# Will this change to a Trainium2 kernel pass its check?

The kernel runs 3 model parts in a row (gemma1b, dsv2, olmo1) on the 8 cores of one Trainium2 chip. It is written with Tile and Bass and kept as a source tree under src/, which a build step joins into one file. The check builds it, runs it in the instruction-level simulator with the race detector on, and compares the outputs with a reference. The source before the change passes.

## The change

~~~diff
--- a/src/schedule.py
+++ b/src/schedule.py
@@ -96,7 +96,7 @@
     with Round(tc, [g.sumsa[:], d.hall0[:], d.hall1[:], d.latall[:]]) as r:
         r.scatter(0, g.parta[:])
         d_layer.pack(env, d)
-        g_ffn.lift_piece(env, g, 0, 4)
+        g_ffn.lift_piece(env, g, 0, 6)
         nc.scalar.preload_act_table_set(LOG_EXP)
         g_fold.run(env, g, second=False)
         stream.gate()
@@ -108,13 +108,13 @@
         d_latent.run(env, d)
         r.gather(3, d.lat[:])
         nc.scalar.preload_act_table_set(GELU)
-        g_ffn.lift_piece(env, g, 4, 7)
-        nc.scalar.preload_act_table_set(LOG_EXP)
+        g_ffn.lift_piece(env, g, 6, 7)
         d_keys.pack(env, d)
         d_queries.run(env, d)
         stream.gate()
         stream.batch(*lifts)
         d_keys.run(env, d)
+    nc.scalar.preload_act_table_set(LOG_EXP)
     d_scores.run(env, d)
     d_mix.run(env, d)
 def dsv2_out(env, d, g, o):
@@ -123,9 +123,7 @@
         g_ffn.lower_piece(env, g, 0, 9)
         r.scatter(3, g.partb[:])
         d_attn_out.run(env, d)
-        env.stream.gate()
         d_ffn.prepare_lower(env, d)
-        env.stream.batch(d_layer.lower_loads(env, d)[0])
         r.gather(1, d.h0[:])
         r.gather(2, d.h1[:])
         g_fold.run(env, g, second=True)
@@ -133,7 +131,7 @@
     d_ffn.pack(env, d)
     d_ffn.lift(env, d)
     env.stream.gate()
-    env.stream.batch(*d_layer.lower_loads(env, d)[1:])
+    env.stream.batch(*d_layer.lower_loads(env, d))
     env.stream.batch(*o_layer.loads(env, o)["k"])
     d_ffn.pack_more(env, d)
     d_ffn.lift_piece(env, d, 0, 1)
~~~

## Review

The diff shows lift_piece split 4 to 6, the LOG_EXP preload moved behind the Round's end, and one gate with its lower_loads batch dropped from dsv2_out. Where are lift_piece, lower_loads, gate, batch and lower_piece defined?

~~~text
$ grep -rnE 'lift_piece|lower_loads|prepare_lower|lower_piece|def (gate|batch|run|pack|pack_more)\b|preload_act_table_set|class Round|class Stream' src
src/olmo1/mix.py:4:def run(env, m):
src/olmo1/cache.py:3:def run(env, m, chunk, banks=(0, 1, 2)):
src/olmo1/token.py:3:def run(env, m):
src/olmo1/entry.py:4:def run(env, m, x):
src/gemma1b/mix.py:4:def run(env, m):
src/gemma1b/queries.py:4:def run(env, m):
src/gemma1b/layer.py:9:def lower_loads(env, m):
src/gemma1b/fold.py:4:def run(env, m, second):
src/gemma1b/ffn.py:27:def lift_piece(env, m, first, last):
src/gemma1b/ffn.py:31:def lower_piece(env, m, first, last):
src/gemma1b/scores.py:5:def run(env, m):
src/gemma1b/attn_out.py:4:def run(env, m):
src/gemma1b/attn_out.py:38:        nc.scalar.preload_act_table_set(GELU)
src/gemma1b/entry.py:28:def run(env, m):
src/gemma1b/keys.py:4:def run(env, m):
src/schedule.py:36:def run(tc, ins, outs, stack):
src/schedule.py:87:    stream.run(g_layer.lower_loads(env, g))
src/schedule.py:99:        g_ffn.lift_piece(env, g, 0, 4)
src/schedule.py:100:        nc.scalar.preload_act_table_set(LOG_EXP)
src/schedule.py:110:        nc.scalar.preload_act_table_set(GELU)
src/schedule.py:111:        g_ffn.lift_piece(env, g, 4, 7)
src/schedule.py:112:        nc.scalar.preload_act_table_set(LOG_EXP)
src/schedule.py:123:        g_ffn.lower_piece(env, g, 0, 9)
src/schedule.py:127:        d_ffn.prepare_lower(env, d)
src/schedule.py:128:        env.stream.batch(d_layer.lower_loads(env, d)[0])
src/schedule.py:136:    env.stream.batch(*d_layer.lower_loads(env, d)[1:])
src/schedule.py:139:    d_ffn.lift_piece(env, d, 0, 1)
src/schedule.py:147:        d_ffn.lift_piece(env, d, 1, 3)
src/schedule.py:148:        nc.scalar.preload_act_table_set(LOG_EXP)
src/schedule.py:161:        nc.scalar.preload_act_table_set(SILU)
src/schedule.py:164:            d_ffn.lift_piece(env, d, tile, tile + 1)
src/schedule.py:165:        nc.scalar.preload_act_table_set(LOG_EXP)
src/schedule.py:169:        d_ffn.lower_piece(env, d, 0, 8)
src/schedule.py:173:        d_ffn.lower_piece(env, d, 8, 16)
src/common/stream.py:1:class Stream:
src/common/stream.py:10:    def gate(self, ahead=False):
src/common/stream.py:12:    def batch(self, *loads):
src/common/stream.py:22:    def run(self, batches):
src/common/setup.py:27:    nc.scalar.preload_act_table_set(LOG_EXP)
src/common/exchange.py:4:class Round:
(56 lines in all)
~~~

The grep pointed to src/common/stream.py for gate, batch and run, and src/gemma1b/ffn.py line 27 for lift_piece. How does gate order the loads, and what does batch issue on which queue?

~~~text
$ cat -n src/common/stream.py | sed -n '1,60p'
1	class Stream:
2	    DEPTH = 8
3	    def __init__(self, tc):
4	        self.tc, self.turn = tc, 0
5	        self.sems = [tc.alloc_semaphore(f"stream{i}") for i in range(self.DEPTH)]
6	        self.pace, self.ticks, self.need = tc.alloc_semaphore("pace"), 0, 0
7	    def tick(self):
8	        self.tc.nc.tensor.nop().then_inc(self.pace, 1)
9	        self.ticks += 1
10	    def gate(self, ahead=False):
11	        self.need = self.ticks + ahead
12	    def batch(self, *loads):
13	        sem = self.sems[self.turn % self.DEPTH]
14	        tensors = list({id(load[0]): load[0] for load in loads}.values())
15	        with self.tc.tile_critical(name=f"load{self.turn}", done={(sem, 16 * len(loads)): [t[:] for t in tensors]}):
16	            if self.need:
17	                self.tc.nc.sync.wait_ge(self.pace, self.need)
18	                self.need = 0
19	            for tensor, source, *dst in loads:
20	                self.tc.nc.sync.dma_start(dst[0] if dst else tensor[:], source).then_inc(sem, 16)
21	        self.turn += 1
22	    def run(self, batches):
23	        for loads in batches:
24	            self.batch(*loads)
25	def pieces(tensor, source, cuts, dst=None):
26	    dst = tensor[:] if dst is None else dst
27	    edges = [0, *cuts, source.shape[1]]
28	    return [(tensor, source[:, a:z, :], dst[:, a:z, :]) for a, z in zip(edges, edges[1:])]
~~~

Which tiles and banks do lift_piece and lower_piece of src/gemma1b/ffn.py touch?

~~~text
$ cat -n src/gemma1b/ffn.py | sed -n '1,70p'
1	from src.common import ffn
2	from src.common.consts import ACT
3	from src.gemma1b.config import FIRST, HIDDEN_TILES, OWN, SPLIT, TILES
4	TILES_ROWS = [(i, rows) for i, (_, rows) in enumerate(HIDDEN_TILES)]
5	AT = [at for at, _ in HIDDEN_TILES]
6	ROWS = [rows for _, rows in HIDDEN_TILES]
7	def _lift(nc, s, m, banks, tiles, hid, a, z, split=0, tick=None):
8	    return ffn.lift(
9	        nc, s, banks, tiles, TILES,
10	        lambda i, k: m.gate[:, k, AT[i] : AT[i] + ROWS[i]],
11	        lambda i, k: m.up[:, k, AT[i] : AT[i] + ROWS[i]],
12	        lambda k: m.hall0[:, :, k, a:z] if k < SPLIT else m.hall1[:, :, k - SPLIT, a:z],
13	        ACT.Gelu_apprx_tanh, lambda i: m.act[:, i, :], lambda i: hid[: ROWS[i], i, :], 8 * (z - a), split, tick,
14	    )
15	def _lower(nc, s, m, banks, outs, hid, part, ready, columns):
16	    ffn.lower(
17	        nc, s, banks, outs, len(ROWS),
18	        lambda n, k: m.down[: ROWS[k], k, 128 * n : 128 * n + 128],
19	        lambda k: hid[: ROWS[k], k, :], ready,
20	        lambda n: part[:, :, n, :], columns, lambda bank: bank.rearrange("p (c t) -> p c t", c=8),
21	    )
22	def first(env, m):
23	    nc, b = env.nc, env.banks
24	    with env.lanes.section("gemma.ffn", [m.hall0, m.hall1, m.gate, m.up, m.down, m.act, m.hida, m.parta, *b[:7]]) as s:
25	        ready = _lift(nc, s, m, b[0:6], TILES_ROWS, m.hida, 0, FIRST, SPLIT, env.stream.tick)
26	        _lower(nc, s, m, b[3:7], range(TILES), m.hida, m.parta, ready, 8 * FIRST)
27	def lift_piece(env, m, first, last):
28	    nc, lanes, b = env.nc, env.lanes, env.banks
29	    with lanes.section("gemma.lift", [m.hall0, m.hall1, m.gate, m.up, m.act, m.hidb, *b[: min(3, last - first)]]) as s:
30	        _lift(nc, s, m, b[0:3], TILES_ROWS[first:last], m.hidb, FIRST, OWN)
31	def lower_piece(env, m, first, last):
32	    nc, lanes, b = env.nc, env.lanes, env.banks
33	    with lanes.section("gemma.lower", [m.hidb, m.down, m.partb, *b[3 : 3 + min(3, last - first)]]) as s:
34	        _lower(nc, s, m, b[3:6], range(first, last), m.hidb, m.partb, (), 8 * (OWN - FIRST))
~~~

Stream.gate, called without ahead, makes the next batch's sync queue wait on pace at the ticks so far, and batch rotates 8 semaphores by turn; lift_piece reads gate and up and writes hidb with banks 0 to 2. The change drops one batch, which shifts the semaphore rotation, and moves the lower load. What files stand in src for the dsv2 layer, the arena and the ffn?

~~~text
$ wc -l src/*
    1 src/NAME
  206 src/build.py
   22 src/common/arena.py
   38 src/common/consts.py
   11 src/common/env.py
   39 src/common/exchange.py
   58 src/common/ffn.py
   33 src/common/heads.py
   17 src/common/leave.py
   17 src/common/norms.py
   37 src/common/order.py
  119 src/common/setup.py
   24 src/common/softmax.py
   28 src/common/stream.py
   19 src/common/tables.py
   27 src/dsv2/attn_out.py
    8 src/dsv2/config.py
   20 src/dsv2/entry.py
   57 src/dsv2/ffn.py
   16 src/dsv2/fold.py
   34 src/dsv2/keys.py
   25 src/dsv2/latent.py
   21 src/dsv2/layer.py
   26 src/dsv2/mix.py
   12 src/dsv2/output.py
   56 src/dsv2/plan.py
   30 src/dsv2/queries.py
   22 src/dsv2/scores.py
   43 src/gemma1b/attn_out.py
    9 src/gemma1b/config.py
   42 src/gemma1b/entry.py
   34 src/gemma1b/ffn.py
   26 src/gemma1b/fold.py
   25 src/gemma1b/keys.py
   14 src/gemma1b/layer.py
   22 src/gemma1b/mix.py
   11 src/gemma1b/output.py
   54 src/gemma1b/plan.py
   22 src/gemma1b/queries.py
   31 src/gemma1b/scores.py
   17 src/main.py
   23 src/olmo1/cache.py
    9 src/olmo1/config.py
   24 src/olmo1/entry.py
   11 src/olmo1/layer.py
   22 src/olmo1/mix.py
   26 src/olmo1/output.py
   35 src/olmo1/plan.py
   40 src/olmo1/scores.py
   31 src/olmo1/token.py
  187 src/schedule.py
 1781 total
~~~

The listing showed src/dsv2/layer.py with 21 lines and src/dsv2/plan.py with 56 lines. How many loads does lower_loads of src/dsv2/layer.py return, of which shape is each item, and does the unsliced unpacking in the change fit batch?

~~~text
$ cat -n src/dsv2/layer.py | sed -n '1,21p'
1	from src.common.stream import pieces
2	def rows(env, name):
3	    return env.ins["dsv2_" + name].rearrange("(k p) n -> p k n", p=128)
4	def attention_loads(env, m):
5	    loads = {name: (w, rows(env, name)) for w, name in ((m.wkv, "w_kv"), (m.wq, "w_q"), (m.lift, "w_lift"))}
6	    loads["w_o"] = pieces(m.wo, rows(env, "w_o"), (1,))
7	    return loads
8	def pack(env, m):
9	    nc = env.nc
10	    with env.lanes.section("dsv2.pack", [m.wq, m.wkv, m.wqr, m.wkr]) as s:
11	        kv = m.wkv[:, :, 512:576].unsqueeze(2).to_broadcast([128, 16, 2, 64])
12	        s.pool.up(nc.gpsimd.tensor_copy(m.wkr[:].rearrange("p k (r e) -> p k r e", r=2), kv))
13	        q = m.wq[:].rearrange("p k (h e) -> p k h e", h=2)[:, :, :, 128:192]
14	        s.pool.up(nc.gpsimd.tensor_copy(m.wqr[:].rearrange("p k (h e) -> p k h e", h=2), q))
15	def lift_loads(env, m):
16	    body = lambda t: t[:, : 16 * 684].rearrange("p (k n) -> p k n", k=16)
17	    return [*pieces(m.gate, rows(env, "w_gate"), (4, 8, 12), body(m.gate)), (m.up, rows(env, "w_up"), body(m.up))]
18	def lower_loads(env, m):
19	    down = env.ins["dsv2_w_down"]
20	    body = down[:640, :].rearrange("(k p) n -> p k n", p=128)
21	    return [*pieces(m.down, body, (2,), m.down[:, :5, :]), (m.down, down[640:, :], m.down[:44, 5, :])]
~~~

The layer returns three loads of m.down, two pieces and the 44-row rest, as a flat list, so batch(*list) gets three loads. Where does src/dsv2/plan.py place gate, up, down, lat, hall and the rest?

~~~text
$ cat -n src/dsv2/plan.py | sed -n '1,56p'
1	from src.common.arena import BF16, F32, WEIGHT as W, WORK as A
2	TABLE = {
3	    "wkv": (W + 69312, [128, 16, 576], BF16),
4	    "wq": (W + 87744, [128, 16, 384], BF16),
5	    "wqr": (W + 100032, [128, 16, 128], BF16),
6	    "lift": (W + 104128, [128, 4, 512], BF16),
7	    "wo": (W + 108224, [128, 2, 2048], BF16),
8	    "gate": (W + 116416, [128, 11040], BF16),
9	    "up": (W, [128, 11040], BF16),
10	    "down": (W + 22080, [128, 6, 2048], BF16),
11	    "wkr": (A + 25152, [128, 16, 128], BF16),
12	    "hall0": (W + 138496, [128, 8, 8, 32], BF16),
13	    "hall1": (W + 142592, [128, 8, 8, 32], BF16),
14	    "xg": (A + 13280, [128, 16, 32], F32),
15	    "sq": (A + 15328, [128, 16, 32], BF16),
16	    "lv": (A + 13280, [128, 4, 256], BF16),
17	    "h0": (A + 16352, [128, 8, 32], BF16),
18	    "h1": (A + 16864, [128, 8, 32], BF16),
19	    "rs": (A + 17376, [128, 32], F32),
20	    "lat": (A + 17504, [128, 5, 32], BF16),
21	    "latg": (A + 17824, [128, 4, 32], F32),
22	    "lsq": (A + 18336, [128, 4, 32], BF16),
23	    "lrs": (A + 18592, [128, 32], F32),
24	    "mix": (A + 18720, [128, 2, 256], BF16),
25	    "latall": (A + 29920, [128, 8, 5, 32], BF16),
26	    "q": (A + 32480, [128, 3, 256], BF16),
27	    "kn": (A + 34016, [128, 2, 256], BF16),
28	    "kr": (A + 35040, [128, 2, 256], BF16),
29	    "v": (A + 36064, [128, 2, 256], BF16),
30	    "t": (A + 47008, [128, 2, 256], F32),
31	    "sm": (W + 146688, [128, 4, 256], F32),
32	    "st": (A + 53888, [128, 16], F32),
33	    "p": (W + 138496, [128, 4, 256], BF16),
34	    "inv": (W + 140544, [128, 2, 256], F32),
35	    "pt": (W + 144640, [128, 2, 2, 256], BF16),
36	    "part": (A + 37088, [128, 8, 16, 32], BF16),
37	    "sums": (A + 22848, [128, 8, 16, 32], BF16),
38	    "x1": (A + 32480, [128, 16, 32], F32),
39	    "hall20": (A + 3328, [128, 8, 8, 32], BF16),
40	    "hall21": (A + 7424, [128, 8, 8, 32], BF16),
41	    "ha0": (A + 17504, [128, 8, 48], BF16),
42	    "ha1": (A + 18272, [128, 8, 48], BF16),
43	    "hb": (A + 37088, [128, 16, 208], BF16),
44	    "act": (A + 34560, [128, 3, 208], F32),
45	    "hida": (A + 19744, [128, 6, 48], BF16),
46	    "hidb": (A, [128, 6, 208], BF16),
47	    "parta": (A + 23232, [128, 8, 16, 6], BF16),
48	    "sumsa": (A + 24768, [128, 8, 16, 6], BF16),
49	    "partb0": (A + 37920, [128, 8, 8, 26], BF16),
50	    "partb1": (A + 41248, [128, 8, 8, 26], BF16),
51	    "sumsb0": (A + 44576, [128, 8, 8, 26], BF16),
52	    "sumsb1": (A + 47904, [128, 8, 8, 26], BF16),
53	    "y1t": (A + 51232, [128, 16, 32], BF16),
54	    "nat0": (A + 23232, [128, 1024], BF16),
55	    "nat1": (A + 20736, [128, 1024], BF16),
56	}
~~~

The table places dsv2 up at W to W+22080, gate at W+116416 to W+138496, and down at W+22080 to W+46656, byte offsets checked against the shapes. Where does src/gemma1b/plan.py place gate, up, down, hidb, act, and the partial sums?

~~~text
$ cat -n src/gemma1b/plan.py | sed -n '1,54p'
1	from src.common.arena import BF16, F32, WEIGHT as W, WORK as A
2	TABLE = {
3	    "wk": (W, [128, 9, 256], BF16),
4	    "wv": (W + 4608, [128, 9, 256], BF16),
5	    "wq": (W + 9216, [128, 9, 256], BF16),
6	    "wo": (W + 13824, [128, 2, 1152], BF16),
7	    "gate": (W + 22080, [128, 9, 864], BF16),
8	    "up": (W + 37632, [128, 9, 864], BF16),
9	    "down": (W + 53184, [128, 7, 1152], BF16),
10	    "xo": (A, [128, 1152], BF16),
11	    "xt": (A + 2304, [128, 9, 48], F32),
12	    "sq": (A + 4032, [128, 9, 48], BF16),
13	    "xg": (A + 4896, [128, 9, 48], F32),
14	    "rs": (A + 49600, [128, 48], F32),
15	    "kprod": (A + 6624, [128, 4, 48], F32),
16	    "ksq": (A + 7392, [128, 2, 48], BF16),
17	    "krs": (A + 7584, [128, 48], F32),
18	    "kvo": (A + 7776, [128, 4, 48], BF16),
19	    "kvall": (A + 8160, [128, 8, 4, 48], BF16),
20	    "hmine": (A + 11232, [128, 8, 9, 24], BF16),
21	    "hq": (A + 39712, [128, 8, 9, 24], BF16),
22	    "vt": (A + 47008, [128, 2, 384], BF16),
23	    "v": (A + 43168, [128, 3, 256], BF16),
24	    "qprod": (A + 15168, [128, 4, 192], F32),
25	    "qsq": (A + 18240, [128, 2, 192], BF16),
26	    "qrs": (A + 19008, [128, 192], F32),
27	    "qt": (A + 19776, [128, 2, 192], BF16),
28	    "sm": (A + 20544, [128, 2, 384], F32),
29	    "p": (A + 23616, [128, 2, 384], BF16),
30	    "inv": (A + 25152, [128, 192], F32),
31	    "qraw": (A + 25920, [128, 2, 192], F32),
32	    "kraw": (A + 27456, [128, 2, 48], F32),
33	    "pt": (A + 28224, [128, 3, 192], BF16),
34	    "st": (A + 29376, [128, 16], F32),
35	    "mix": (A + 29440, [128, 2, 192], BF16),
36	    "yhead": (A + 15168, [128, 8, 9, 24], BF16),
37	    "ysums": (A + 49792, [128, 8, 9, 24], BF16),
38	    "t": (A + 30208, [128, 9, 48], F32),
39	    "h20": (A + 31936, [128, 5, 48], BF16),
40	    "h21": (A + 32416, [128, 4, 48], BF16),
41	    "x1": (A + 45280, [128, 9, 48], F32),
42	    "hall0": (A + 32800, [128, 8, 5, 48], BF16),
43	    "hall1": (A + 36640, [128, 8, 4, 48], BF16),
44	    "act": (A, [128, 3, 256], F32),
45	    "hida": (A + 3072, [128, 7, 256], BF16),
46	    "hidb": (A + 52096, [128, 7, 128], BF16),
47	    "parta": (A + 6912, [128, 8, 9, 32], BF16),
48	    "partb": (A, [128, 8, 9, 16], BF16),
49	    "sumsa": (A + 20544, [128, 8, 9, 32], BF16),
50	    "sumsb": (A + 49792, [128, 8, 9, 16], BF16),
51	    "fold": (A + 11520, [128, 9, 32], F32),
52	    "fsq": (A + 12672, [128, 9, 32], BF16),
53	    "nat": (A + 26304, [128, 1152], BF16),
54	}
~~~

Gemma gate and up lie at W+22080 to W+53184, under dsv2 down at W+22080 to W+46656, so the lower load must follow the last lift_piece. What does d_ffn.prepare_lower write in src/dsv2/ffn.py, and which ticks stand in lift and pack?

~~~text
$ cat -n src/dsv2/ffn.py | sed -n '1,57p'
1	from src.common import ffn
2	from src.common.consts import ACT
3	from src.dsv2.config import FIRST, HIDDEN_ROWS, OWN, SPLIT, TILES
4	TILES_ROWS = list(enumerate(HIDDEN_ROWS))
5	def prepare(env, m):
6	    for t in (m.gate, m.up):
7	        env.nc.gpsimd.memset(t[:, 16 * 684 :], 0.0)
8	def prepare_lower(env, m):
9	    env.nc.gpsimd.memset(m.down[:, 5, :], 0.0)
10	def _lift(nc, s, m, banks, tiles, hid, moving, columns, split=0, tick=None):
11	    return ffn.lift(
12	        nc, s, banks, tiles, TILES,
13	        lambda i, k: m.gate[:, 684 * k + 128 * i : 684 * k + 128 * i + 128],
14	        lambda i, k: m.up[:, 684 * k + 128 * i : 684 * k + 128 * i + 128],
15	        moving,
16	        ACT.Silu, lambda i: m.act[:, i, :], lambda i: hid[: HIDDEN_ROWS[i], i, :], columns, split, tick,
17	    )
18	def _lower(nc, s, m, banks, outs, hid, out, ready, columns):
19	    ffn.lower(
20	        nc, s, banks, outs, 6,
21	        lambda n, k: m.down[:, k, 128 * n : 128 * n + 128],
22	        lambda k: hid[:, k, :], ready,
23	        out, columns, lambda bank: bank.rearrange("p (c t) -> p c t", c=8),
24	    )
25	def lift(env, m):
26	    nc, b = env.nc, env.banks
27	    with env.lanes.section("dsv2.lift", [m.ha0, m.ha1, m.gate, m.up, m.act, m.hida, m.hidb, *b[:6]]) as s:
28	        nc.vector.memset(m.hida[:, 5, :], 0.0)
29	        clear = s.dve.up(nc.vector.memset(m.hidb[:, 5, :], 0.0))
30	        nc.vector.wait_ge(s.dve.sem, clear)
31	        moving = lambda k: (m.ha0, m.ha1)[k // SPLIT][:, k % SPLIT, :]
32	        _lift(nc, s, m, b[0:6], TILES_ROWS, m.hida, moving, 8 * FIRST, SPLIT, env.stream.tick)
33	def lower(env, m):
34	    nc, b = env.nc, env.banks
35	    with env.lanes.section("dsv2.lower", [m.hida, m.down, m.parta, *b[3:7]]) as s:
36	        _lower(nc, s, m, b[3:7], range(TILES), m.hida, lambda n: m.parta[:, :, n, :], (), 8 * FIRST)
37	def pack(env, m):
38	    nc = env.nc
39	    for hall, out in ((m.hall20, m.ha0), (m.hall21, m.ha1)):
40	        with env.lanes.section("dsv2.pack", [hall, out]) as s:
41	            s.dve.up(nc.vector.tensor_copy(out[:].rearrange("p n (c t) -> p c n t", c=8), hall[:, :, :, :FIRST]))
42	def pack_more(env, m):
43	    nc = env.nc
44	    with env.lanes.section("dsv2.pack_more", [m.hall20, m.hall21, m.hb]) as s:
45	        for i, hall in enumerate((m.hall20, m.hall21)):
46	            dst = m.hb[:, SPLIT * i : SPLIT * i + SPLIT, :].rearrange("p n (c t) -> p c n t", c=8)
47	            s.dve.up(nc.vector.tensor_copy(dst, hall[:, :, :, FIRST:]))
48	def lift_piece(env, m, first, last):
49	    nc, b = env.nc, env.banks
50	    with env.lanes.section("dsv2.lift", [m.hb, m.gate, m.up, m.act, m.hidb, *b[5 : 5 + min(3, last - first)]]) as s:
51	        _lift(nc, s, m, b[5:8], TILES_ROWS[first:last], m.hidb, lambda k: m.hb[:, k, :], 8 * (OWN - FIRST))
52	def lower_piece(env, m, first, last):
53	    nc, b = env.nc, env.banks
54	    half = first // SPLIT
55	    part = (m.partb0, m.partb1)[half]
56	    with env.lanes.section("dsv2.lower", [m.hidb, m.down, part, *b[5 : 5 + min(3, last - first)]]) as s:
57	        _lower(nc, s, m, b[5:8], range(first, last), m.hidb, lambda n: part[:, :, n - SPLIT * half, :], (), 8 * (OWN - FIRST))
~~~

The memset in prepare_lower covers row 5 of m.down on gpsimd, before the loads in both versions; lift passes stream.tick. The hazards are the memset against the load, gemma up and gate read by the last piece, and the shifted semaphore turns. How does common ffn.lift order its banks, act slots and ticks?

~~~text
$ cat -n src/common/ffn.py | sed -n '1,58p'
1	from src.common.consts import ALU
2	def lift(nc, s, banks, tiles, depth, gate, up, moving, act_fn, act, hidden, columns, split=0, tick=None):
3	    pe, sc, dve = s.pe, s.act, s.dve
4	    ring, counts, fulls = 3 if split else len(banks), [], {}
5	    def products(bank, at, w, m, ks):
6	        for k in ks:
7	            last = nc.tensor.matmul(bank[: w(m, k).shape[-1], at : at + columns], w(m, k), moving(k), start=k == 0, stop=k == depth - 1)
8	        return last
9	    if split:
10	        for ks in (range(split), range(split, depth)):
11	            for i, (m, _) in enumerate(tiles[:ring]):
12	                products(banks[2 * i], 0, gate, m, ks)
13	                last = products(banks[2 * i + 1], 0, up, m, ks)
14	                if ks[-1] == depth - 1:
15	                    fulls[i] = pe.up(last)
16	                elif i == 0 and tick:
17	                    tick()
18	    for i, (m, rows) in enumerate(tiles):
19	        wide = split and i < ring
20	        bank, second = (banks[2 * i], banks[2 * i + 1]) if wide else (banks[i % ring],) * 2
21	        at = 0 if wide else 256
22	        if not wide:
23	            if i >= ring:
24	                nc.tensor.wait_ge(dve.sem, counts[i - ring])
25	            products(bank, 0, gate, m, range(depth))
26	            fulls[i] = pe.up(products(bank, 256, up, m, range(depth)))
27	        nc.scalar.wait_ge(pe.sem, fulls[i])
28	        if i >= ring:
29	            nc.scalar.wait_ge(dve.sem, counts[i - ring])
30	        lit = sc.up(nc.scalar.activation(act(i % ring)[:rows, :columns], bank[:rows, :columns], act_fn))
31	        nc.vector.wait_ge(sc.sem, lit)
32	        counts.append(dve.up(nc.vector.tensor_tensor(hidden(m), act(i % ring)[:rows, :columns], second[:rows, at : at + columns], ALU.mult)))
33	    return counts
34	def lower(nc, s, banks, outs, depth, down, hidden, ready, out, columns, view):
35	    pe, sc, dve = s.pe, s.act, s.dve
36	    ring, freed = len(banks), []
37	    for i, n in enumerate(outs):
38	        bank = banks[i % ring]
39	        if i >= ring:
40	            line, count = freed[i - ring]
41	            nc.tensor.wait_ge(line.sem, count)
42	        for k in range(depth):
43	            if i == 0 and ready:
44	                nc.tensor.wait_ge(dve.sem, ready[min(max(k, 2), len(ready) - 1)])
45	            last = nc.tensor.matmul(bank[:, :columns], down(n, k), hidden(k), start=k == 0, stop=k == depth - 1)
46	        full = pe.up(last)
47	        if i % 2:
48	            nc.vector.wait_ge(pe.sem, full)
49	            freed.append((dve, dve.up(nc.vector.tensor_copy(out(n), view(bank[:, :columns])))))
50	        else:
51	            nc.scalar.wait_ge(pe.sem, full)
52	            freed.append((sc, sc.up(nc.scalar.copy(out(n), view(bank[:, :columns])))))
53	def fold(nc, pe, ident, bank, parts, columns, tick=None):
54	    for r in range(8):
55	        last = nc.tensor.matmul(bank[:, :columns], ident[:, :], parts(r), start=r == 0, stop=r == 7)
56	        if tick and r == 0:
57	            tick()
58	    return pe.up(last)
~~~

ffn.lift makes tensor and scalar wait for the vector count of tile i-3 before bank or act reuse, and ticks once per split lift, so six tiles over three banks are guarded there. Which lines of docs explain done= and the critical body?

~~~text
$ grep -rnE 'done=|tile_critical' docs
(library or docs, not printed)
~~~

The grep pointed to docs/trainium-docs/programming-models/02-tile.md lines 118 to 160 for critical sections with done=. Which engines wait at the entry there, for which earlier accesses, and what does the page demand of shared semaphores?

~~~text
$ cat -n docs/trainium-docs/programming-models/02-tile.md | sed -n '114,172p'
(library or docs, not printed)
~~~

The page has Tile hold back an instruction of a done= body until earlier work on its operands is over. For a semaphore listed in done=, an increment made by this core is held until the count of the section before it is full, which covers the shifted rotation. The rest of src/schedule.py decides who uses d.down, bytes W+22080 to W+46656, and the pace next. Which calls follow the moved batch, and where is the first reader of d.down?

~~~text
$ cat -n src/schedule.py | sed -n '132,187p'
132	def dsv2_ffn(env, d, o):
133	    d_ffn.pack(env, d)
134	    d_ffn.lift(env, d)
135	    env.stream.gate()
136	    env.stream.batch(*d_layer.lower_loads(env, d)[1:])
137	    env.stream.batch(*o_layer.loads(env, o)["k"])
138	    d_ffn.pack_more(env, d)
139	    d_ffn.lift_piece(env, d, 0, 1)
140	    d_ffn.lower(env, d)
141	def tail(env, g, d, o, outs):
142	    nc, tc, stream = env.nc, env.tc, env.stream
143	    y0, y1, y2 = g_output.buffer(env), d_output.buffers(env), o_output.buffer(env)
144	    into = [d.sumsa[:], o.hall[:], o.mixall[:], d.sumsb0[:], d.sumsb1[:], o.res[:], y0[:], y1[0][:], y1[1][:], y2[:]]
145	    with Round(tc, into) as r:
146	        r.scatter(0, d.parta[:])
147	        d_ffn.lift_piece(env, d, 1, 3)
148	        nc.scalar.preload_act_table_set(LOG_EXP)
149	        g_output.rows(env, g)
150	        d_fold.first(env, d)
151	        stream.gate()
152	        more = o_layer.loads(env, o)
153	        stream.batch(*more["qkv"])
154	        stream.batch(*more["v"])
155	        stream.batch(*more["wo"])
156	        o_entry.run(env, o, d.y1t)
157	        r.gather(1, o.h[:])
158	        r.scatter(5, d.y1t[:, :, 0:6].rearrange("p (s n) t -> p s n t", s=8))
159	        r.to_rank0(6, g.nat[:48, :], g_output.place(y0))
160	        on_rank0(tc, lambda: nc.sync.dma_start(outs[0][:, :], y0[:, :]))
161	        nc.scalar.preload_act_table_set(SILU)
162	        for tile in range(3, 6):
163	            o_cache.run(env, o, tile - 3)
164	            d_ffn.lift_piece(env, d, tile, tile + 1)
165	        nc.scalar.preload_act_table_set(LOG_EXP)
166	        o_cache.run(env, o, 3)
167	        o_token.run(env, o)
168	        o_output.residual(env, o)
169	        d_ffn.lower_piece(env, d, 0, 8)
170	        r.scatter(3, d.partb0[:])
171	        o_scores.products(env, o)
172	        o_scores.weights(env, o)
173	        d_ffn.lower_piece(env, d, 8, 16)
174	        r.scatter(4, d.partb1[:])
175	        o_scores.flip(env, o)
176	        o_mix.run(env, o)
177	        r.gather(2, o.mix[:])
178	        d_fold.second(env, d, 0)
179	        d_output.rows(env, d, 0)
180	        r.to_rank0(7, d.nat0[:32, :], g_output.place(y1[0]))
181	        on_rank0(tc, lambda: d_output.store(env, y1, 0, outs[1]))
182	        d_fold.second(env, d, 1)
183	        d_output.rows(env, d, 1)
184	        r.to_rank0(8, d.nat1[:32, :], g_output.place(y1[1]))
185	        o_output.project(env, o)
186	        r.to_rank0(9, o.y[:48, :], o_output.place(y2))
187	        on_rank0(tc, lambda: (d_output.store(env, y1, 1, outs[1]), nc.sync.dma_start(outs[2][:, :], y2[:, :])))
~~~

The moved batch stands before d_ffn.lower in dsv2_ffn, and the six-tile piece lists banks 0 to 2. The bank wait is printed in src/common/ffn.py, line 24, the wait before act reuse at line 29, and the pace wait in src/common/stream.py, line 17; the order of tiles that share bytes is left to library rules. Does the check on the changed kernel agree with a pass?

## Verdict

1. The change splits gemma's lift 6+1, moves the LOG_EXP preload, which still precedes d_scores, and merges the dsv2 down loads behind the later gate.
2. Six tiles on three banks: src/common/ffn.py 23-29 makes tensor and scalar wait for the vector count of tile i-3. Piece 6-7 lists and uses bank 0 (gemma1b/ffn.py 29).
3. Dsv2 down (W+22080 to W+46656) lies over gemma gate and up. By the Tile page, tensors that share bytes through alloc_sbuf_tensor_at calls with differing names are ordered against each other at a body's edges and outside bodies; if the plan's tiles are placed so, Tile orders the load behind the lift pieces. The load now comes later still. Row 5's memset stays ahead of its load. The batch still precedes d_ffn.lower.
4. Stream turns shift by one; for a semaphore listed in done=, Tile adds the entry count to the body's own wait_ge and holds this core's increments until the count of the section before is full. Batch declares 16 per load, here 48.
5. Deadlock weighs most: sync waits on pace up to the tick of d_ffn.lift, which is traced before and reads gate and up, loaded earlier. The old second batch had this same gate. No cycle found.

Forecast: passes.

## The check

~~~text
tile_stack_gemma1b_dsv2_olmo1.py: 49 modules, 1623 lines
Relative error of output 0 in the simulator: 5.003e-03
Relative error of output 1 in the simulator: 6.582e-03
Relative error of output 2 in the simulator: 7.500e-03
1 passed
~~~

## What the pass rests on

The check passed with relative errors 5.003e-03, 6.582e-03 and 7.500e-03. The tensor wait at src/common/ffn.py line 24 is the guard that tiles 4 and 5 of the longer piece newly need. Does the race detector judge by order of waits or by overlap in time?

~~~text
$ grep -rnE 'race detector|RaceCondition|happens-before|vector clock' docs
(library or docs, not printed)
~~~

The grep pointed to docs/trainium-docs/memories/02-psum.md line 206: the detector asks two engines for an order per bank and quadrant, whatever the bytes. The patch keeps the tensor wait for tile 3 and drops it for tiles 4 and 5, which the change added to the first piece. Does the check report the missing order?

In an unsplit src/common/ffn.py lift, the tensor wait at line 24 keeps the products of tile i off banks[i % ring] until vector has multiplied tile i-3. The piece 0 to 6 now has tiles 4 and 5, which reuse banks 1 and 2. Without their wait, tensor knows only that vector finished tile 0, so its matmuls of tile 4 write bank 1 unordered with the scalar and vector reads of tile 1. The run should fail as a data race named by the race detector, likely between tensor and scalar or vector.

~~~diff
--- a/src/common/ffn.py
+++ b/src/common/ffn.py
@@ -21,7 +21,8 @@
         at = 0 if wide else 256
         if not wide:
             if i >= ring:
-                nc.tensor.wait_ge(dve.sem, counts[i - ring])
+                if split or i == ring:
+                    nc.tensor.wait_ge(dve.sem, counts[i - ring])
             products(bank, 0, gate, m, range(depth))
             fulls[i] = pe.up(products(bank, 256, up, m, range(depth)))
         nc.scalar.wait_ge(pe.sem, fulls[i])
~~~

The build should succeed, and the simulated run should stop with a race report, RaceCondition or PsumBankConflict, on bank1 or bank2 between a matmul of the gemma lift and an unordered scalar or vector read of that bank.

~~~text
tile_stack_gemma1b_dsv2_olmo1.py: 49 modules, 1624 lines
E   concourse.bass_interp.WorkerRaceCondition: Worker process crashed during simulation: 1 (exit code 1), 2 (exit code 1), 3 (exit code 1), 4 (exit code 1), 5 (exit code 1), 6 (exit code 1), 7 (exit code 1), 8 (exit code 1)
E   Worker 1 raised bass_rust.PsumBankConflict: PSUM bank conflict (core 0): PE WRITE(bank1) and the earlier DVE READ(bank1) both use PSUM bank 1, partitions 0-31, and nothing orders them: the earlier instruction is DVE instruction #85 and engine PE is only synchronized with DVE instructions through #84. Two engines may not access one 2048-byte PSUM bank within the same 32-partition quadrant at the same time, reads included and whether or not their bytes overlap (here partitions 0-127 on DVE and 0-127 on PE): the bank is one single-ported RAM per partition and the hardware does not arbitrate. On trn2 the NEFF runs to completion and NRT reports TRAINIUM_NC_ERROR_TYPE_PSUM_COLLISION (NRT_EXEC_COMPLETED_WITH_ERR, code 1004), a colliding read can return corrupted data and a colliding Activation or DVE write is mostly dropped; measured for every pairing of a PE write, an Activation read or write and a DVE read or write in one block, clean across quadrants and across banks. Order the two with a semaphore wait, or put them on different banks. (neuron-cc's scheduler fences such pairs, in a p
E   Prior Instruction I-1084 : DVE TensorTensor wait:S[lane_act1]>=8 out=[dt.bfloat16@timed_kernel/gemma_hidb_155_set+128:[[896, 128], [1, 128]]] in=[dt.float32@timed_kernel/gemma_act_153_set+256:[[768, 128], [1, 128]], dt.float32@bank1_set+256:[[512, 128], [1, 128]]] op=AluOpType.mult  update:S[lane_dve1]++1 layer=timed_kernel
E   Current Instruction I-1131 :  PE Matmult out=[dt.float32@bank1_set:[[512, 128], [1, 128]]] in=[dt.bfloat16@timed_kernel/gemma_hall0_151_set+32:[[1920, 128], [240, 8], [1, 16]], dt.bfloat16@timed_kernel/gemma_gate_116_set+512:[[7776, 128], [1, 128]]] start_tensor_calc=True stop_tensor_calc=False tile_size=(128, 128) tile_position=(0, 0)  layer=timed_kernel
E   Prior READ AP: PhysicalAccessPattern(ap=[[512, 128], [1, 128]], offset=256, dtype=dt.float32, dynamic_ap_info=None, memref='bank1', memsetref='bank1_set', shape_register=None, bass_ap=None)
E   Current WRITE AP: PhysicalAccessPattern(ap=[[512, 128], [1, 128]], offset=0, dtype=dt.float32, dynamic_ap_info=None, memref='bank1', memsetref='bank1_set', shape_register=None, bass_ap=None)
E   Prior Instruction Traceback:
E     File "test_sim_stack_gemma1b_dsv2_olmo1.py", line 1161, in test_tile_stack_gemma1b_dsv2_olmo1
E       _rtest()
E     File "test_sim_stack_gemma1b_dsv2_olmo1.py", line 867, in test_tile_stack_gemma1b_dsv2_olmo1
E       _ret = tile_stack_gemma1b_dsv2_olmo1_kernel(tc, ins, outs)
E     File "src/main.py:17, in tile_stack_gemma1b_dsv2_olmo1_kernel
E       schedule__run(tc, {name: ap for name, ap in ins.items()}, outs, stack)
E     File "src/schedule.py:46, in schedule__run
E       schedule__dsv2_attention(env, d, g, o)
E     File "src/schedule.py:99, in schedule__dsv2_attention
E       gemma1b_ffn__lift_piece(env, g, 0, 6)
E     File "src/gemma1b/ffn.py:30, in gemma1b_ffn__lift_piece
E       gemma1b_ffn___lift(nc, s, m, b[0:3], gemma1b_ffn__TILES_ROWS[first:last], m.hidb, gemma1b_config__FIRST, gemma1b_config__OWN)
E     File "src/gemma1b/ffn.py:8, in gemma1b_ffn___lift
E       return common_ffn__lift(
E     File "src/common/ffn.py:33, in common_ffn__lift
E       counts.append(dve.up(nc.vector.tensor_tensor(hidden(m), act(i % ring)[:rows, :columns], second[:rows, at : at + columns], common_consts__ALU.mult)))
E   Current Instruction Traceback:
E     File "test_sim_stack_gemma1b_dsv2_olmo1.py", line 1161, in test_tile_stack_gemma1b_dsv2_olmo1
E       _rtest()
E     File "test_sim_stack_gemma1b_dsv2_olmo1.py", line 867, in test_tile_stack_gemma1b_dsv2_olmo1
E       _ret = tile_stack_gemma1b_dsv2_olmo1_kernel(tc, ins, outs)
E     File "src/main.py:17, in tile_stack_gemma1b_dsv2_olmo1_kernel
E       schedule__run(tc, {name: ap for name, ap in ins.items()}, outs, stack)
E     File "src/schedule.py:46, in schedule__run
E       schedule__dsv2_attention(env, d, g, o)
E     File "src/schedule.py:99, in schedule__dsv2_attention
E       gemma1b_ffn__lift_piece(env, g, 0, 6)
E     File "src/gemma1b/ffn.py:30, in gemma1b_ffn__lift_piece
E       gemma1b_ffn___lift(nc, s, m, b[0:3], gemma1b_ffn__TILES_ROWS[first:last], m.hidb, gemma1b_config__FIRST, gemma1b_config__OWN)
E     File "src/gemma1b/ffn.py:8, in gemma1b_ffn___lift
E       return common_ffn__lift(
E     File "src/common/ffn.py:26, in common_ffn__lift
E       products(bank, 0, gate, m, range(depth))
E     File "src/common/ffn.py:7, in products
E       last = nc.tensor.matmul(bank[: w(m, k).shape[-1], at : at + columns], w(m, k), moving(k), start=k == 0, stop=k == depth - 1)
E   (The other workers' errors are in this exception's `raised`, and on stderr.)
1 failed
~~~

## Why

The change makes the first gemma `lift_piece` cover six tiles on banks 0 to 2, so its tiles 4 and 5 reuse banks 1 and 2. In `src/common/ffn.py`, line 24 makes tensor wait on `dve.sem` for the vector count of the tile three earlier. With that wait the changed kernel passed. With it dropped for tiles 4 and 5, worker 1 raised `PsumBankConflict`: a PE write to bank1 was unordered with the earlier DVE read, PE being synchronized with DVE through instruction #84 and the read being #85. The runs do not isolate the moved `LOG_EXP` preload or the merged dsv2 `down` loads.

Where a gemma `lift_piece` reused a bank, the kernel held with tensor waiting for the vector count of three tiles earlier, and failed when tiles 4 and 5 lost that wait.

Read before the verdict: src/common/stream.py:1-60, src/gemma1b/ffn.py:1-70, src/dsv2/layer.py:1-21, src/dsv2/plan.py:1-56, src/gemma1b/plan.py:1-54, src/dsv2/ffn.py:1-57, src/common/ffn.py:1-58, docs/trainium-docs/programming-models/02-tile.md:114-172, src/schedule.py:132-187.
